# Will this change to a Trainium2 kernel pass its check?

The kernel runs 3 model parts in a row (qwen306, citri, f5) on the 8 cores of one Trainium2 chip. It is written with Tile and Bass and kept as a source tree under src/, which a build step joins into one file. The check builds it, runs it in the instruction-level simulator with the race detector on, and compares the outputs with a reference. The source before the change passes.

## The change

~~~diff
--- a/src/citri/config.py
+++ b/src/citri/config.py
@@ -7,6 +7,6 @@
 B_AT = (74, 72)
 POSITIONS = 640
 EPS = 1e-6
-WARM = {"halo": 7, "gelu": 8, "pool": (2, 4), "gate": (5, 6)}
+WARM = {"halo": 7, "gelu": 8, "down": 2, "pool": (2, 4), "gate": (5, 6)}
 EDGE = 52
 
--- a/src/citri/mix.py
+++ b/src/citri/mix.py
@@ -108,6 +108,7 @@
         for k0 in range(0, HT, 4):
             for i in range(3):
                 down(i, k0, k0 + 4)
+            warm(k, s, WARM["down"] if k0 < 8 else 0, 7)
         for i in range(3, CT):
             m = down(i)
         done = s.pe(m)
--- a/src/qwen306/qkv.py
+++ b/src/qwen306/qkv.py
@@ -16,6 +16,8 @@
         self.ws = {n: k.q[f"ws{n}"] for n, _, _ in QKV}
         self.pe_t, self.ev_t, self.pe_q, self.ev_q, self.roped, self.pe_r, self.ev_r, self.rstd, self.qk, self.ee, self.sums, self.head_r = ({} for _ in range(12))
     def step(self, t):
+        if t == 0:
+            warm(self.k, self.s, WARM_START, 5)
         if t == 1:
             self.project(0, "qk")
         if t < TILES:
@@ -37,8 +39,9 @@
             self.rope_tables(t - 2)
         if 3 <= t < TILES + 3:
             self.rotate(t - 3)
-        if t >= 4:
-            self.turn_heads(t - 4)
+        if t >= 5:
+            for i in (0, 1) if t == 5 else (t - 4,):
+                self.turn_heads(i)
     def turn_x(self, i):
         nc, q, s = self.k.nc, self.k.q, self.s
         bank = self.k.arena.bank16(TURN_X[i % 2])
~~~

## Review

No result has been printed yet. The change adds warm calls in the citri mix and the qwen306 qkv step, and delays turn_heads(0) by one step. This look reads src/qwen306/qkv.py to find what step writes and waits on.

~~~text
$ cat -n src/qwen306/qkv.py | sed -n '1,80p'
1	from concourse import mybir
2	from src.common.mm import chain, cols, turn_blocks
3	from src.common.warm import warm
4	from src.qwen306.config import D, EPS, HEAD, KT, SCALE, TILES, WARM_START
5	from src.qwen306.plan import QKV
6	ALU, ACT = mybir.AluOpType, mybir.ActivationFunctionType
7	STEPS = TILES + 4
8	EAGER = 2
9	TURN_X, TURN_HEADS, PROJECT = (0, 7), 1, (2, 3, 4)
10	class Qkv:
11	    def __init__(self, k, s):
12	        self.k, self.s, st = k, s, k.q["stat"]
13	        self.ssx, self.ex, self.rx, self.eex = (st[:, 8 * i : 8 * i + 8] for i in range(4))
14	        self.ssh = st[:, 32:56].rearrange("p (i h) -> p i h", h=3)
15	        self.w, self.scaled = {n: k.stream.use(s, f"w{n}")[0].t for n, _, _ in QKV}, {}
16	        self.ws = {n: k.q[f"ws{n}"] for n, _, _ in QKV}
17	        self.pe_t, self.ev_t, self.pe_q, self.ev_q, self.roped, self.pe_r, self.ev_r, self.rstd, self.qk, self.ee, self.sums, self.head_r = ({} for _ in range(12))
18	    def step(self, t):
19	        if t == 1:
20	            self.project(0, "qk")
21	        if t < TILES:
22	            self.turn_x(t)
23	        if t == 1:
24	            self.project(0, "v")
25	        if t == 0:
26	            self.ones = self.s.dve(self.k.nc.vector.memset(self.k.q["V"][:, :, 128:129], 1.0))
27	            self.scale_weights()
28	        if 2 <= t <= TILES:
29	            self.project(t - 1)
30	        if t == 1:
31	            self.gains()
32	        if t < TILES:
33	            self.row_stats(t)
34	        if 2 <= t < TILES + 2:
35	            self.normed(t - 2)
36	        if t in (2, 3):
37	            self.rope_tables(t - 2)
38	        if 3 <= t < TILES + 3:
39	            self.rotate(t - 3)
40	        if t >= 4:
41	            self.turn_heads(t - 4)
42	    def turn_x(self, i):
43	        nc, q, s = self.k.nc, self.k.q, self.s
44	        bank = self.k.arena.bank16(TURN_X[i % 2])
45	        s.pe.need(self.ev_t.get(i - 2))
46	        self.pe_t[i] = s.pe(turn_blocks(s, bank, [q[f"xin{i}"][:, kk::8] for kk in range(KT)]))
47	        s.dve.need(self.pe_t[i], self.pe_q.get(i - 4))
48	        out = q["xT"][:, i % 4]
49	        if i < EAGER:
50	            self.ev_t[i] = s.dve(nc.vector.tensor_tensor(out=out, in0=bank.rearrange("p (k n) -> p k n", k=KT), in1=q["ga"][:].unsqueeze(2).to_broadcast([128, KT, 128]), op=ALU.mult))
51	        else:
52	            self.ev_t[i] = s.dve(nc.vector.tensor_copy(out.rearrange("p k n -> p (k n)"), bank))
53	        if i == 0:
54	            warm(self.k, s, WARM_START, 5)
55	    def row_stats(self, i):
56	        nc, q, s = self.k.nc, self.k.q, self.s
57	        col = lambda ap: ap[:, i : i + 1]
58	        x, junk, who = q[f"xin{i}"][:], q[f"junkx{i % 2}"][:], (s.act, s.dve)[i % 2]
59	        who.need(self.rstd.get(i - 2))
60	        if i % 2:
61	            a = s.dve(nc.vector.scalar_tensor_tensor(out=junk, in0=x, scalar=1.0, in1=x, op0=ALU.mult, op1=ALU.mult, accum_out=col(self.ssx)))
62	        else:
63	            a = s.act(nc.scalar.activation(junk, x, ACT.Square, accum_out=col(self.ssx)))
64	        s.pool.need(a)
65	        a = s.pool(nc.gpsimd.tensor_scalar(out=col(self.ex), in0=col(self.ssx), scalar1=1.0 / D, scalar2=EPS, op0=ALU.mult, op1=ALU.add))
66	        s.pool.need(a)
67	        self.ee[i] = s.pool(nc.gpsimd.tensor_scalar(out=col(self.eex), in0=col(self.ex), scalar1=EPS, scalar2=None, op0=ALU.mult))
68	        self.rstd[i] = s.pool(nc.gpsimd.tensor_tensor(out=col(self.rx), in0=col(self.ex), in1=self.k.consts.minus_half[:], op=ALU.pow))
69	    def scale_weights(self):
70	        nc, q, s = self.k.nc, self.k.q, self.s
71	        for name, _, n in QKV:
72	            for kk in range(KT):
73	                w, ws, g = cols(self.w[name], kk, n), cols(self.ws[name], kk, n), q["ga"][:, kk : kk + 1]
74	                if name == "v":
75	                    m = s.act(nc.scalar.activation(ws, w, ACT.Copy, scale=g))
76	                else:
77	                    m = s.dve(nc.vector.tensor_scalar(out=ws, in0=w, scalar1=g, scalar2=None, op0=ALU.mult))
78	            self.scaled[name] = m
79	    def gains(self):
80	        k, s, gain = self.k, self.s, self.k.arena.bank(5)[:, 0:256]
~~~

step issues turn_x at line 22 and turn_heads at line 41; gains takes a view of bank 5 at line 80, and bank 7 is TURN_X's second bank. This look asks what turn_heads and rotate write, which slots they reuse per tile, and what project waits on.

~~~text
$ cat -n src/qwen306/qkv.py | sed -n '79,158p'
79	    def gains(self):
80	        k, s, gain = self.k, self.s, self.k.arena.bank(5)[:, 0:256]
81	        k.consts.turn_rows(s, 0, 6, ())
82	        for j, n in enumerate(("g_qn", "g_kn")):
83	            m = k.nc.tensor.matmul(cols(gain, j), *reversed(k.consts.bias_row(n, 0, 128)), start=True, stop=True)
84	        s.act.need(s.pe(m))
85	        self.gain = s.act(k.nc.scalar.copy(k.q["gain"][:], gain))
86	    def rope_tables(self, kind):
87	        nc, q, s = self.k.nc, self.k.q, self.s
88	        s.dve.need(self.gain)
89	        wide = lambda e: q["gain"][:, 128 * kind + e : 128 * kind + e + 64].unsqueeze(1).to_broadcast([128, 8, 64])
90	        for e in (0, 64):
91	            nc.vector.tensor_tensor(out=q["ropeA"][:, :, kind, e : e + 64], in0=q["cos"][:], in1=wide(e), op=ALU.mult)
92	        nc.vector.scalar_tensor_tensor(out=q["ropeB"][:, :, kind, 0:64], in0=q["sin"][:], scalar=-1.0, in1=wide(64), op0=ALU.mult, op1=ALU.mult)
93	        self.tables = s.dve(nc.vector.tensor_tensor(out=q["ropeB"][:, :, kind, 64:128], in0=q["sin"][:], in1=wide(0), op=ALU.mult))
94	        s.ends_at(self.tables, q["gain"], q["cos"], q["sin"])
95	    def project(self, i, names="qkv"):
96	        nc, q, s = self.k.nc, self.k.q, self.s
97	        acc, r = self.k.arena.bank(PROJECT[i % 3]), self.ssh[:, i, :]
98	        s.pe.need(self.ev_t[i], self.ev_q.get(i - 3))
99	        for name, at, n in QKV:
100	            if name not in names:
101	                continue
102	            s.pe.need(self.scaled[name] if i >= EAGER else None)
103	            w = self.w[name] if i < EAGER else self.ws[name]
104	            m = chain(s, acc[:, at : at + n], [(q["xT"][:, i % 4, kk, :], cols(w, kk, n)) for kk in range(KT)])
105	        if "v" not in names:
106	            return
107	        self.pe_q[i] = s.pe(m)
108	        s.act.need(self.pe_q[i], self.sums.get(i - 2))
109	        for h in range(3):
110	            sums = s.act(nc.scalar.activation(q["junk"][:, i % 2, 128 * h : 128 * h + 128], acc[:, 128 * h : 128 * h + 128], ACT.Square, accum_out=r[:, h : h + 1]))
111	        self.sums[i] = sums
112	        s.pool.need(sums, self.ee.get(i))
113	        m = s.pool(nc.gpsimd.tensor_scalar(out=r, in0=r, scalar1=1.0 / HEAD, scalar2=self.eex[:, i : i + 1], op0=ALU.mult, op1=ALU.add))
114	        s.pool.need(m)
115	        s.pool.need(s.pool(nc.gpsimd.tensor_tensor(out=r, in0=r, in1=self.k.consts.minus_half[:].to_broadcast([128, 3]), op=ALU.pow)))
116	        self.head_r[i] = s.pool(nc.gpsimd.tensor_scalar(out=r[:, 2:3], in0=r[:, 2:3], scalar1=SCALE, scalar2=None, op0=ALU.mult))
117	    def normed(self, i):
118	        nc, q, s = self.k.nc, self.k.q, self.s
119	        acc = self.k.arena.bank(PROJECT[i % 3])
120	        s.act.need(self.head_r[i], self.roped.get(i - 2))
121	        for h in range(3):
122	            cut = slice(128 * h, 128 * h + 128)
123	            self.qk[i] = s.act(nc.scalar.activation(q["qk"][:, i % 2, cut], acc[:, cut], ACT.Identity, scale=self.ssh[:, i, h : h + 1]))
124	        s.act.need(self.rstd[i])
125	        self.ev_q[i] = s.act(nc.scalar.activation(q["V"][:, i, 0:128], acc[:, 384:512], ACT.Identity, scale=self.rx[:, i : i + 1]))
126	    def rotate(self, i):
127	        nc, q, s = self.k.nc, self.k.q, self.s
128	        s.dve.need(self.tables, self.qk[i])
129	        qk, t1, t2, rop = (q[n][:, i % 2, :] for n in ("qk", "t1", "t2", "rop"))
130	        a, b = q["ropeA"][:, i], q["ropeB"][:, i]
131	        for h0, h1, kind in ((0, 2, 0), (2, 3, 1)):
132	            cut = lambda ap, c0, c1: ap.rearrange("p (h e) -> p h e", e=128)[:, h0:h1, c0:c1]
133	            wide = lambda ap, c0, c1: ap[:, kind : kind + 1, c0:c1].to_broadcast([128, h1 - h0, c1 - c0])
134	            nc.vector.tensor_tensor(out=cut(t1, 0, 128), in0=cut(qk, 0, 128), in1=wide(a, 0, 128), op=ALU.mult)
135	            nc.vector.tensor_tensor(out=cut(t2, 0, 64), in0=cut(qk, 64, 128), in1=wide(b, 0, 64), op=ALU.mult)
136	            m = s.dve(nc.vector.tensor_tensor(out=cut(t2, 64, 128), in0=cut(qk, 0, 64), in1=wide(b, 64, 128), op=ALU.mult))
137	        s.dve.need(m, self.pe_r.get(i - 2))
138	        self.roped[i] = s.dve(nc.vector.tensor_tensor(out=rop, in0=t1, in1=t2, op=ALU.add))
139	    def turn_heads(self, i):
140	        nc, q, s = self.k.nc, self.k.q, self.s
141	        bank = self.k.arena.bank16(TURN_HEADS)[:, 0:384]
142	        s.pe.need(self.roped[i], self.ev_r.get(i - 1))
143	        self.pe_r[i] = s.pe(turn_blocks(s, bank, [cols(q["rop"][:, i % 2, :], h) for h in range(3)]))
144	        mover, dst, src = s.act if i > 5 else s.dve, q["qkT"][:, :, 128 * i : 128 * i + 128], bank.rearrange("p (h n) -> p h n", h=3)
145	        mover.need(self.pe_r[i])
146	        self.ev_r[i] = mover(nc.scalar.copy(dst, src) if i > 5 else nc.vector.tensor_copy(dst, src))
147	    def close(self):
148	        q, s = self.k.q, self.s
149	        for name, _, _ in QKV:
150	            self.k.stream.free(s, f"w{name}", self.pe_q[7])
151	            s.ends_at(self.pe_q[7], self.ws[name])
152	        s.ends_at(self.ev_t[7], q["ga"])
153	        s.ends_at(self.ev_q[7], q["stat"])
154	        for i in range(TILES):
155	            s.ends_at(self.roped[i], q[f"xin{i}"])
156	        s.ends_at(self.pe_q[7], q["xT"])
157	        s.ends_at(self.roped[7], *(q[n] for n in ("qk", "ropeA", "ropeB", "t1", "t2", "junk", "junkx0", "junkx1")), self.k.consts.minus_half)
158	        s.ends_at(self.pe_r[7], q["rop"])
~~~

turn_heads sets pe_r at line 143 and rotate needs pe_r.get(i - 2) at line 137, with rop indexed by i % 2; rotate runs ahead of turn_heads in step. qkv.py line 3 imports warm from src/common/warm.py. This look asks what warm reads, writes and waits on.

~~~text
$ cat -n src/common/warm.py | sed -n '1,20p'
1	def warm(k, s, n, bank):
2	    if n:
3	        cols = k.arena.warm[:]
4	        for _ in range(n):
5	            m = k.nc.tensor.matmul(k.arena.bank(bank), cols[:, 0:128], cols, start=True, stop=True)
6	        s.ends_at(s.pe(m), k.arena.warm, k.arena.psum[bank // 2])
~~~

The hazards so far: the rop slot of rotate(2) at t 5, whose need finds no pe_r[0] if turn_heads(0) is issued later; PSUM bank 5 before turn_x; bank 7 in mix. This look asks where need, ends_at and the engine wrappers are defined.

~~~text
$ grep -rnE '^class |def (need|ends_at|__call__|wait|bank|bank16|at)\b' src
src/qwen306/attention.py:14:class Woven:
src/qwen306/qkv.py:10:class Qkv:
src/common/kit.py:7:class Kit:
src/common/arena.py:8:class Arena:
src/common/arena.py:16:    def at(self, name, shape, dtype, offset):
src/common/arena.py:26:    def bank(self, i):
src/common/arena.py:28:    def bank16(self, i):
src/common/stream.py:4:class Item:
src/common/stream.py:8:class Stream:
src/common/order.py:2:class Mark(NamedTuple):
src/common/order.py:5:class Lane:
src/common/order.py:8:    def __call__(self, inst):
src/common/order.py:12:    def need(self, *marks):
src/common/order.py:17:class Section:
src/common/order.py:35:    def ends_at(self, mark, *tensors):
src/common/consts.py:5:class Consts:
src/common/exchange.py:9:class Group:
src/common/attend.py:3:class Attention:
src/common/attend.py:39:    def bank(self, t):
src/build.py:43:class Module:
src/f5/attention.py:75:class Columns:
~~~

The change puts warm(k, s, n, 7) between rounds of down in the citri mix. This look asks which banks down writes, whether bank 7 is one of them, and who reads bank 7 there.

~~~text
$ cat -n src/citri/mix.py | sed -n '60,135p'
60	            for g in range(3):
61	                project(g, (0,), k0, k0 + 3)
62	        rest = rstd_diagonal(k, s, [t["sq"][:, i, :] for i in range(CT)], [sq[i // 3] for i in range(CT)], n, BACK, EPS, 3, t["rs"], t["diag"])
63	        next(rest)
64	        for g in range(2):
65	            up.append(s.pe(project(g, range(1, 4))))
66	        def bias(g):
67	            s.dve.need(up[g])
68	            added = ar.bank(4 + g)[:, 0 : 4 * n + 4].rearrange("p (k n) -> p k n", k=4)[:, :, n]
69	            return s.dve(nc.vector.tensor_tensor(out=t["bias"][:, 4 * g : 4 * g + 4], in0=added, in1=c.span(f"b_up{b}")[:, 4 * g : 4 * g + 4], op=ALU.add))
70	        biased = [bias(0)]
71	        rstd, m = spread(k, s, t["diag"], n, 3, next(rest))
72	        s.dve.need(m)
73	        spreaded = s.dve(nc.vector.tensor_copy(t["rstd"][:, 0:n], rstd))
74	        s.ends_at(spreaded, ar.psum[1])
75	        up.append(s.pe(project(2, range(1, 4))))
76	        warm(k, s, WARM["gelu"], 7)
77	        gelu, summed = [], []
78	        own = [(at, t["sums"][:, e]) for e, at in enumerate((slice(A_AT[b], A_AT[b] + 64), slice(B_AT[b], B_AT[b] + 16)))]
79	        def total(g):
80	            four = slice(4 * g, 4 * g + 4)
81	            s.dve.need(gelu[g])
82	            for at, sums in own:
83	                m = s.dve(nc.vector.tensor_reduce(out=sums[:, four], in_=t["hid"][:, four, at], axis=AX.X, op=ALU.add))
84	            s.dve.need(m)
85	            summed.append(s.dve(nc.vector.tensor_tensor(out=t["hid"][:, four, n], in0=own[0][1][:, four], in1=own[1][1][:, four], op=ALU.add)))
86	        for g in range(3):
87	            if g:
88	                biased.append(bias(g))
89	            pre, four = t[f"pre{g % 2}"][:, :, 0:n], lambda ap: ap.unsqueeze(1).to_broadcast([128, 4, n])
90	            s.dve.need(up[g], spreaded, gelu[g - 2] if g > 1 else None)
91	            m = s.dve(nc.vector.tensor_tensor(out=pre, in0=ar.bank(4 + g)[:, 0 : 4 * n + 4].rearrange("p (k n) -> p k n", k=4)[:, :, 0:n], in1=four(t["rstd"][:, 0:n]), op=ALU.mult))
92	            s.ends_at(m, ar.psum[(4 + g) // 2])
93	            s.dve.need(m, biased[g])
94	            m = s.dve(nc.vector.tensor_tensor(out=pre, in0=pre, in1=t["bias"][:, 4 * g : 4 * g + 4].unsqueeze(2).to_broadcast([128, 4, n]), op=ALU.add))
95	            s.act.need(m)
96	            gelu.append(s.act(nc.scalar.activation(t["hid"][:, 4 * g : 4 * g + 4, 0:n], pre, ACT.Gelu_apprx_tanh)))
97	            s.ends_at(gelu[g], t[f"pre{g % 2}"])
98	            if g:
99	                total(g - 1)
100	        s.ends_at(m, t["rstd"], t["bias"])
101	        total(2)
102	        downs = [k.stream.use(s, f"cdown{b}{j}") for j in range(3)]
103	        def down(i, k0=0, k1=HT):
104	            for kk in range(k0, k1, 4):
105	                s.pe.need(summed[kk // 4], downs[kk // 4][1])
106	            pairs = [(cols(blocks(downs[kk // 4][0].t, 4)[:, kk % 4, :], i), t["hid"][:, kk, 0 : n + 1]) for kk in range(k0, k1)]
107	            return chain(s, y_of(k, b, i, n + 1), pairs, first=not k0, more=k1 < HT)
108	        for k0 in range(0, HT, 4):
109	            for i in range(3):
110	                down(i, k0, k0 + 4)
111	        for i in range(3, CT):
112	            m = down(i)
113	        done = s.pe(m)
114	        s.dve.need(done)
115	        for bank, banks in ((ar.psum[0], 2), (ar.psum[1], 1)):
116	            got = bank[:, 0 : 512 * banks].rearrange("p (a n) -> p a n", n=512)[:, :, n :: n + 1][:, :, 0:2]
117	            out = t["part"][:].rearrange("p (h a) -> p a h", h=2)[:, 0:2] if banks == 2 else t["part"][:].rearrange("p (h a) -> p a h", h=2)[:, 2:3]
118	            pooled = s.dve(nc.vector.tensor_copy(out, got))
119	        for j in range(3):
120	            k.stream.free(s, f"cup{b}{j}", up[j])
121	            k.stream.free(s, f"cdown{b}{j}", done)
122	        s.ends_at(conv, *(xc if b else [t["xc0"]]), dg, c.cols16)
123	        s.ends_at(sq[1], t["cen"])
124	        s.ends_at(cen[1], t["mean"])
125	        s.ends_at(up[2], t["h"], t["sq"])
126	        s.ends_at(done, t["hid"])
127	        s.ends_at(pooled, t["part"], t["sums"], *ar.psum)
128	        s.ends_at(h[1], c.cols[1])
129	        s.ends_at(biased[2], c.cols[2])
~~~

warm issues n matmuls into the given bank on PE, reads the warm tile, and registers ends_at for it and for the PSUM pair; in mix, line 91 reads bank 6 for g 2 and line 127 ends all pairs with pooled. This look asks how order.py turns need and ends_at into semaphore waits.

~~~text
$ cat -n src/common/order.py | sed -n '1,70p'
1	from typing import NamedTuple
2	class Mark(NamedTuple):
3	    lane: object
4	    n: int
5	class Lane:
6	    def __init__(self, engine, sem):
7	        self.engine, self.sem, self.n, self.seen = engine, sem, 0, {}
8	    def __call__(self, inst):
9	        inst.then_inc(self.sem, 1)
10	        self.n += 1
11	        return Mark(self, self.n)
12	    def need(self, *marks):
13	        for m in marks:
14	            if m is not None and self.seen.get(m.lane, 0) < m.n:
15	                self.engine.wait_ge(m.lane.sem, m.n)
16	                self.seen[m.lane] = m.n
17	class Section:
18	    def __init__(self, kit, name):
19	        self.kit, self.name, nc = kit, name, kit.nc
20	        self.pe = Lane(nc.tensor, kit.sems["pe"])
21	        self.act = Lane(nc.scalar, kit.sems["act"])
22	        self.dve = Lane(nc.vector, kit.sems["dve"])
23	        self.pool = Lane(nc.gpsimd, kit.sems["pool"])
24	        self.sp = Lane(nc.sync, kit.sems["sp"])
25	        self.dmas, self.ends, self.done = {}, {}, {}
26	    def __enter__(self):
27	        self.guard = self.kit.tc.tile_critical(name=self.name, done=self.done)
28	        self.guard.__enter__()
29	        return self
30	    def dma(self, sem, out, in_, engine=None):
31	        lane = self.dmas.setdefault(id(sem), Lane(None, sem))
32	        (engine or self.kit.nc.sync).dma_start(out=out, in_=in_).then_inc(sem, 16)
33	        lane.n += 16
34	        return Mark(lane, lane.n)
35	    def ends_at(self, mark, *tensors):
36	        for t in tensors:
37	            self.ends[id(t)] = (t, mark)
38	    def __exit__(self, *exc):
39	        if exc[0] is None:
40	            for t, mark in self.ends.values():
41	                self.done.setdefault((mark.lane.sem, mark.n), []).append(t[:])
42	            for lane in (self.pe, self.act, self.dve, self.pool, self.sp, *self.dmas.values()):
43	                if lane.n:
44	                    self.done.setdefault((lane.sem, lane.n), [])
45	        return self.guard.__exit__(*exc)
~~~

warm writes bank 5 at t 0 in the changed step, ahead of turn_x(0). This look asks where qwen306 constructs Qkv and drives step, and whether other code between the steps reads or writes banks 1, 5 or 7 or the qkT tile that turn_heads fills.

~~~text
$ grep -rnE 'Qkv|STEPS|TILES|\.step\(|qkT|bank16|bank\(|ev_r|pe_r|"rop"' src/qwen306
src/qwen306/config.py:2:TILES = TOK // 128
src/qwen306/config.py:9:A_TILES, B_TILES = (3, 4, 5, 6), (7, 0, 1, 2)
src/qwen306/output.py:2:from src.qwen306.config import B_TILES
src/qwen306/output.py:12:            for j, tile in enumerate(B_TILES):
src/qwen306/mlp.py:23:            bank = ar.bank(2 * pair + j % 2)
src/qwen306/mlp.py:33:        sil, gate, up = q["sil"][:, j % 2, :], ar.bank(j % 2), ar.bank(2 + j % 2)
src/qwen306/mlp.py:56:        return chain(s, cols(k.arena.bank(bank), m8 - c0), pairs, [ready[kk // 4] for kk in range(k0, k1)], first=not k0, more=k1 < HT)
src/qwen306/mlp.py:96:            m = s.act(nc.scalar.copy(flat(part[:, at : at + c1 - c0, :]), ar.bank(bank)[:, 0 : 128 * (c1 - c0)]))
src/qwen306/mlp.py:111:            acc = ar.bank(bank)[:, 0 : 128 * (c1 - c0)]
src/qwen306/mlp.py:124:            m = turn_blocks(s, cols(ar.bank16(0), kk), [q["y0T"][:, kk, :]])
src/qwen306/mlp.py:127:        out = s.act(nc.scalar.copy(q["y0n"][:], ar.bank16(0)))
src/qwen306/plan.py:17:    "rop": (41472, [P, 2, 384], BF16),
src/qwen306/plan.py:22:    "qkT": (45568, [P, 3, 1024], BF16),
src/qwen306/attention.py:3:from src.qwen306.config import A_TILES, B_TILES
src/qwen306/attention.py:4:from src.qwen306.qkv import STEPS, Qkv
src/qwen306/attention.py:9:    if i in A_TILES:
src/qwen306/attention.py:12:    j = 16 * B_TILES.index(i)
src/qwen306/attention.py:23:            nc.tensor.matmul(acc[:, c0:c1], q["qkT"][:, h, 128 * i : 128 * i + 128], q["qkT"][:, 2, c0:c1], start=True, stop=c1 < n)
src/qwen306/attention.py:30:        keys = x.ev_r[ORDER[u // 2]]
src/qwen306/attention.py:32:            return ar.bank(7 * (u % 2)), (keys, exp.get(u - 2), x.ev_t[7])
src/qwen306/attention.py:33:        return ar.psum[u % 2], (keys, exp.get(u - 2), exp.get(u - 3), x.ev_r[7], x.ev_q[7], x.ev_q[6])
src/qwen306/attention.py:37:            self.s, self.x = s, Qkv(k, s)
src/qwen306/attention.py:39:            self.a = a = Attention(k, s, [i + 1 for i in ORDER], q, self.scores, self.collect, self.room, lambda u: u < 2 * EARLY or 7 in x.ev_r, lambda t: t in (3, 5), lambda kt: (x.ev_q[kt], x.ones), lambda: (a.exp[2 * EARLY - 1],))
src/qwen306/attention.py:41:            for t in range(STEPS):
src/qwen306/attention.py:44:                x.step(t)
src/qwen306/attention.py:48:            s.ends_at(a.score[15], q["qkT"], k.consts.mask)
src/qwen306/qkv.py:4:from src.qwen306.config import D, EPS, HEAD, KT, SCALE, TILES, WARM_START
src/qwen306/qkv.py:7:STEPS = TILES + 4
src/qwen306/qkv.py:10:class Qkv:
src/qwen306/qkv.py:17:        self.pe_t, self.ev_t, self.pe_q, self.ev_q, self.roped, self.pe_r, self.ev_r, self.rstd, self.qk, self.ee, self.sums, self.head_r = ({} for _ in range(12))
src/qwen306/qkv.py:21:        if t < TILES:
src/qwen306/qkv.py:28:        if 2 <= t <= TILES:
src/qwen306/qkv.py:32:        if t < TILES:
src/qwen306/qkv.py:34:        if 2 <= t < TILES + 2:
src/qwen306/qkv.py:38:        if 3 <= t < TILES + 3:
src/qwen306/qkv.py:44:        bank = self.k.arena.bank16(TURN_X[i % 2])
src/qwen306/qkv.py:80:        k, s, gain = self.k, self.s, self.k.arena.bank(5)[:, 0:256]
src/qwen306/qkv.py:97:        acc, r = self.k.arena.bank(PROJECT[i % 3]), self.ssh[:, i, :]
src/qwen306/qkv.py:119:        acc = self.k.arena.bank(PROJECT[i % 3])
src/qwen306/qkv.py:129:        qk, t1, t2, rop = (q[n][:, i % 2, :] for n in ("qk", "t1", "t2", "rop"))
(53 lines in all)
~~~

Lane.need drops a None mark at order.py line 14, so rotate(2) with no pe_r[0] yet would emit no wait for it. The grep shows attention.py line 30 indexing x.ev_r by tile number. This look asks when scores is called between steps, and whether that key exists then.

~~~text
$ cat -n src/qwen306/attention.py | sed -n '1,75p'
1	from src.common.attend import Attention
2	from src.common.order import Section
3	from src.qwen306.config import A_TILES, B_TILES
4	from src.qwen306.qkv import STEPS, Qkv
5	ORDER = (0, 1, 2, 7, 3, 6, 5, 4)
6	EARLY = 3
7	BESIDE = {9: 2, 10: 2, 11: 2}
8	def place_of(q, i):
9	    if i in A_TILES:
10	        j = 2 * (i - 3)
11	        return q["mixSA"][:, j : j + 2], 2
12	    j = 16 * B_TILES.index(i)
13	    return q["mixSB"][:, :, :, j : j + 16], 8
14	class Woven:
15	    def __init__(self, k):
16	        self.k = k
17	    def scores(self, u, acc):
18	        nc, q, c = self.k.nc, self.k.q, self.k.consts
19	        i, h = ORDER[u // 2], u % 2
20	        n = 128 * (i + 1)
21	        for c0 in range(0, n, 512):
22	            c1 = min(c0 + 512, n)
23	            nc.tensor.matmul(acc[:, c0:c1], q["qkT"][:, h, 128 * i : 128 * i + 128], q["qkT"][:, 2, c0:c1], start=True, stop=c1 < n)
24	        return nc.tensor.matmul(acc[:, n - 128 : n], c.ident[:], c.mask[:], start=False, stop=True)
25	    def collect(self, t, acc):
26	        dst, ns = place_of(self.k.q, ORDER[t])
27	        return self.s.act(self.k.nc.scalar.copy(dst, acc.rearrange("p (h s t) -> p s h t", h=2, s=ns)))
28	    def room(self, u):
29	        x, exp, ar = self.x, self.a.exp, self.k.arena
30	        keys = x.ev_r[ORDER[u // 2]]
31	        if u < 2 * EARLY:
32	            return ar.bank(7 * (u % 2)), (keys, exp.get(u - 2), x.ev_t[7])
33	        return ar.psum[u % 2], (keys, exp.get(u - 2), exp.get(u - 3), x.ev_r[7], x.ev_q[7], x.ev_q[6])
34	    def run(self):
35	        k, q = self.k, self.k.q
36	        with Section(k, "qwen_attention") as s:
37	            self.s, self.x = s, Qkv(k, s)
38	            x = self.x
39	            self.a = a = Attention(k, s, [i + 1 for i in ORDER], q, self.scores, self.collect, self.room, lambda u: u < 2 * EARLY or 7 in x.ev_r, lambda t: t in (3, 5), lambda kt: (x.ev_q[kt], x.ones), lambda: (a.exp[2 * EARLY - 1],))
40	            units = a.run()
41	            for t in range(STEPS):
42	                for _ in range(BESIDE.get(t, 0)):
43	                    next(units)
44	                x.step(t)
45	            x.close()
46	            for _ in units:
47	                pass
48	            s.ends_at(a.score[15], q["qkT"], k.consts.mask)
49	            s.ends_at(a.out[3], q["mixSB"])
50	            s.ends_at(a.out[7], q["mixSA"])
~~~

attention.py line 44 runs step after the units of lines 42-43, first at t 9, when ev_r[0] to ev_r[4] exist. WARM in src/citri/config.py has no down entry before the change, and the printed part of mix.py uses b, n and y_of, which are bound above line 60. This look asks what y_of and the section head of mix.py do, and how bank 7 is used there.

~~~text
$ cat -n src/citri/mix.py | sed -n '1,60p'
1	from concourse import mybir
2	from src.common.mm import blocks, chain, cols
3	from src.common.norm import rstd_diagonal, spread
4	from src.common.order import Section
5	from src.common.warm import warm
6	from src.citri.config import A_AT, B_AT, C, COLS, CT, EPS, HT, TAPS, WARM
7	from src.citri.halo import own_columns
8	ALU, ACT, AX = mybir.AluOpType, mybir.ActivationFunctionType, mybir.AxisListType
9	BACK = 1024.0 / C
10	def diagonals(k, s, b, part):
11	    for i in range(10 * part, 10 * part + 10):
12	        m = s.dve(k.nc.vector.tensor_scalar(out=k.t[f"dg{b}"][:, i, :], in0=k.consts.ident[:], scalar1=k.consts.col(f"taps{b}", i), scalar2=None, op0=ALU.mult))
13	    s.ends_at(m, k.t[f"dg{b}"], k.consts.cols[1], k.consts.ident)
14	def sums(k, x):
15	    x.all_gather((k.t["parts"][:], k.t["part"][:], "R p f -> S p R f"))
16	def y_of(k, b, i, n):
17	    at = (COLS[b] + 1) * (i // 3)
18	    return k.arena.bank(i % 3)[:, at : at + n]
19	def block(k, b):
20	    nc, t, c, ar = k.nc, k.t, k.consts, k.arena
21	    n, dg = COLS[b], k.t[f"dg{b}"]
22	    xc = [t[f"xc1{i}"] for i in range(CT)] if b else [t["xc0"][:, i, :] for i in range(CT)]
23	    part = lambda name: t[name][:, :, 0:n]
24	    part3 = lambda bank: bank[:, 0 : 3 * n].rearrange("p (k n) -> p k n", k=3)
25	    tap = c.where[f"taps{b}"][1]
26	    with Section(k, f"citri_mix{b}") as s:
27	        if b == 0:
28	            own = own_columns(k, s)
29	            warm(k, s, WARM["halo"], 4)
30	            s.pe.need(own)
31	        wide = lambda i: c.cols16[:, tap + i : tap + i + 1].to_broadcast([128, 128])
32	        m = chain(s, ar.bank(2)[:, 0:n], [(wide(j * CT + i), xc[i][:, j : j + n]) for i in range(CT) for j in range(TAPS)])
33	        s.act.need(s.pe(m))
34	        m = s.act(nc.scalar.activation(t["mean"][:, 0:n], ar.bank(2)[:, 0:n], ACT.Copy, scale=-1.0 / C))
35	        s.dve.need(m)
36	        s.dve(nc.vector.tensor_copy(t["h"][:, :, n : n + 1], c.span(f"b_a{b}").unsqueeze(2)))
37	        cen, sq, h = [], [], []
38	        gain = c.span(f"g_a{b}").unsqueeze(2).to_broadcast([128, CT, n])
39	        for g in range(2):
40	            u, three = part3(ar.bank(g)), slice(3 * g, 3 * g + 3)
41	            for i in range(3 * g, 3 * g + 3):
42	                m = chain(s, u[:, i - 3 * g, :], [(dg[:, j * CT + i, :], xc[i][:, j : j + n]) for j in range(TAPS)])
43	            conv = s.pe(m)
44	            s.dve.need(conv)
45	            cen.append(s.dve(nc.vector.tensor_tensor(out=part("cen")[:, three, :], in0=u, in1=t["mean"][:, 0:n].unsqueeze(1).to_broadcast([128, 3, n]), op=ALU.add)))
46	            s.act.need(cen[g])
47	            sq.append(s.act(nc.scalar.activation(part("sq")[:, three, :], part("cen")[:, three, :], ACT.Square)))
48	            s.dve.need(cen[g])
49	            h.append(s.dve(nc.vector.tensor_tensor(out=part("h")[:, three, :], in0=part("cen")[:, three, :], in1=gain[:, three, :], op=ALU.mult)))
50	        s.ends_at(cen[1], ar.psum[0])
51	        up = []
52	        items = [k.stream.use(s, f"cup{b}{g}") for g in range(3)]
53	        def project(g, tiles, k0=0, k1=CT):
54	            s.pe.need(items[g][1])
55	            for i in tiles:
56	                pairs = [(cols(blocks(items[g][0].t, CT)[:, kk, :], i), t["h"][:, kk, 0 : n + 1]) for kk in range(k0, k1)]
57	                m = chain(s, cols(ar.bank(4 + g), i, n + 1), pairs, [h[kk // 3] for kk in range(k0, k1)], first=not k0, more=k1 < CT)
58	            return m
59	        for k0 in (0, 3):
60	            for g in range(3):
~~~

Section enters tile_critical with a done table of semaphore values and tiles. This look asks which docs lines describe entry waits and done.

~~~text
$ grep -rnE 'tile_critical|done=' docs/trainium-docs/programming-models/02-tile.md
(library or docs, not printed)
~~~

mix.py lines 108-110 call down in rounds, and line 107 gives chain first=not k0 and more=k1 < HT, so that groups stay open across the added warm. chain keeps accumulation open in the banks of y_of, and the added warm starts groups in bank 7. This look asks what the PSUM page says on start, stop and groups held open in other banks.

~~~text
$ grep -rnE 'start=True|accumulation group|other bank|pending' docs/trainium-docs/memories/02-psum.md
(library or docs, not printed)
~~~

The psum page lines 14 and 169 make groups a matter of one bank and quadrant, so bank 7 does not touch banks 0 to 2. This look asks what 02-tile.md says around line 140 on entry waits.

~~~text
$ cat -n docs/trainium-docs/programming-models/02-tile.md | sed -n '116,162p'
(library or docs, not printed)
~~~

rop has two slots, and plan.py line 17 places slot 0 at 41472. 02-tile.md says that Tile adds no waits between instructions within a section body; with done=, an instruction of the body still waits for what came earlier on the tensors that it accesses. The question left is whether the run reports the unordered rop accesses.

## Verdict

1. The change adds a warm call to mix.py after each down round (with a count of 0 once k0 is 8), adds a warm in qkv.py before turn_x(0), and moves turn_heads(0) from step 4 to step 5.
2. Mix: warm writes bank 7, y_of (line 18) uses banks 0 to 2, and groups are per bank. Line 91 reads banks 4 to 6, and line 127 overwrites the pair 3 mark with pooled. Closed on those lines.
3. Bank 5 at t 0: gains writes it later on PE at t 1. With done=, Tile adds the waits for earlier work on the tensors that the body accesses. Closed.
4. Attention: its first unit is at t 9 (attention.py lines 7, 41-44), when ev_r[0] to ev_r[4] exist. No missing key and no cycle.
5. rop: rotate(2) and turn_heads(0) both use slot 0 (qkv.py lines 129, 143). Before, turn_heads(0) at t 4 set pe_r[0] and made DVE wait for it at line 145, ahead of rotate(2) at t 5; the need at line 137 then found it already seen. Now rotate(2) is emitted first, pe_r.get(0) is None, and order.py line 14 drops it.
6. Nothing else orders them: turn_heads(0) needs roped[0] on PE, not roped[2]. At t 5 PE's other needs ahead of it are ev_t[3], ev_t[4], ev_q[1] and the scaled marks; DVE's up to the write of rop are pe_t[5], pe_q[1], rstd[3], tables, qk[2] and its own m, and none of these marks comes from turn_heads(0). Tile adds no waits between the instructions of the body.
7. rotate(3) at t 6 finds pe_r[1], so slot 1 is safe. The DVE write and PE read of slot 0 are unordered: this weighs most and fires as a data race.

Forecast: data race.

## The check

~~~text
tile_stack_qwen306_citri_f5.py: 33 modules, 1904 lines
E   concourse.bass_interp.WorkerRaceCondition: Worker process crashed during simulation: 1 (exit code 1), 2 (exit code 1), 3 (exit code 1), 4 (exit code 1), 5 (exit code 1), 6 (exit code 1), 7 (exit code 1), 8 (exit code 1)
E   Worker 1 raised bass_rust.RaceCondition: Single-core race (core 0)
E   WRITE(timed_kernel/q_rop_130) without proper synchronization with prior op READ(timed_kernel/q_rop_130) which is PE instruction #180, but this WRITE is only synchronized with PE instructions through #155.
E   Prior Instruction I-823 :  PE Matmult out=[dt.bfloat16@pair0_set+1024:[[2048, 128], [1, 128]]] in=[dt.bfloat16@timed_kernel/ident_97_set:[[128, 128], [1, 128]], dt.bfloat16@timed_kernel/q_rop_130_set:[[768, 128], [1, 128]]] start_tensor_calc=True stop_tensor_calc=True is_transpose=True tile_size=(128, 128) tile_position=(0, 0)  layer=timed_kernel
E   Current Instruction I-822 : DVE TensorTensor wait:S[lane_dve]>=47 out=[dt.bfloat16@timed_kernel/q_rop_130_set:[[768, 128], [1, 384]]] in=[dt.bfloat16@timed_kernel/q_t1_128_set:[[768, 128], [1, 384]], dt.bfloat16@timed_kernel/q_t2_129_set:[[768, 128], [1, 384]]] op=AluOpType.add  update:S[lane_dve]++1 layer=timed_kernel
E   Prior READ AP: PhysicalAccessPattern(ap=[[768, 128], [1, 128]], offset=0, dtype=dt.bfloat16, dynamic_ap_info=None, memref='timed_kernel/q_rop_130', memsetref='timed_kernel/q_rop_130_set', shape_register=None, bass_ap=None)
E   Current WRITE AP: PhysicalAccessPattern(ap=[[768, 128], [1, 384]], offset=0, dtype=dt.bfloat16, dynamic_ap_info=None, memref='timed_kernel/q_rop_130', memsetref='timed_kernel/q_rop_130_set', shape_register=None, bass_ap=None)
E   Shadow view of prior READ:337
E   Shadow view of current WRITE:308
E   Prior Instruction Traceback:
E     File "test_sim_stack_qwen306_citri_f5.py", line 1161, in test_tile_stack_qwen306_citri_f5
E       _rtest()
E     File "test_sim_stack_qwen306_citri_f5.py", line 867, in test_tile_stack_qwen306_citri_f5
E       _ret = tile_stack_qwen306_citri_f5_kernel(tc, ins, outs)
E     File "src/main.py:12, in tile_stack_qwen306_citri_f5_kernel
E       schedule__run(common_kit__Kit(tc, ins, outs, stack))
E     File "src/schedule.py:31, in schedule__run
E       schedule__qwen(k)
E     File "src/schedule.py:42, in schedule__qwen
E       qwen306_attention__Woven(k).run()
E     File "src/qwen306/attention.py:44, in run
E       x.step(t)
E     File "src/qwen306/qkv.py:44, in step
E       self.turn_heads(i)
E     File "src/qwen306/qkv.py:146, in turn_heads
E       self.pe_r[i] = s.pe(common_mm__turn_blocks(s, bank, [common_mm__cols(q["rop"][:, i % 2, :], h) for h in range(3)]))
E     File "src/common/mm.py:15, in common_mm__turn_blocks
E       m = s.kit.nc.tensor.transpose(bank[0:rows, at : at + width], x, s.kit.consts.ident[0:width, 0:width])
E   Current Instruction Traceback:
E     File "test_sim_stack_qwen306_citri_f5.py", line 1161, in test_tile_stack_qwen306_citri_f5
E       _rtest()
E     File "test_sim_stack_qwen306_citri_f5.py", line 867, in test_tile_stack_qwen306_citri_f5
E       _ret = tile_stack_qwen306_citri_f5_kernel(tc, ins, outs)
E     File "src/main.py:12, in tile_stack_qwen306_citri_f5_kernel
E       schedule__run(common_kit__Kit(tc, ins, outs, stack))
E     File "src/schedule.py:31, in schedule__run
E       schedule__qwen(k)
E     File "src/schedule.py:42, in schedule__qwen
E       qwen306_attention__Woven(k).run()
E     File "src/qwen306/attention.py:44, in run
...
E     File "src/qwen306/qkv.py:141, in rotate
E       self.roped[i] = s.dve(nc.vector.tensor_tensor(out=rop, in0=t1, in1=t2, op=qwen306_qkv__ALU.add))
E   caused by RuntimeError: in instruction I-822: OpDebugInfo(OpDebugInfoData { op_name: None, tensorizer_id: None, filename: Some("tile_stack_qwen306_citri_f5.py"), lineno: Some(1017), bass_funcname: Some("qwen306_qkv__Qkv.rotate"), kernel_name: Some("test_tile_stack_qwen306_citri_f5:timed_kernel"), 
E   (The other workers' errors are in this exception's `raised`, and on stderr.)
1 failed
~~~

## Finding the cause

The run answered that the rop accesses are reported: a DVE write against PE reads. The question is whether issuing turn_heads(0) at step 5 ahead of rotate(2) restores the wait.

The message names the write of q_rop at offset 0 by DVE (qkv.py line 141, rotate) against the read by PE transposes (line 146, turn_heads), with the write synchronized with PE instructions through #155 while the read is #180. rop has two slots, i % 2, so rotate(2) overwrites what turn_heads(0) reads. The change to the last condition of step moved turn_heads(0) from t 4 to t 5, after rotate(2) in the same step. When rotate(2) is emitted, pe_r has no entry 0, so need(pe_r.get(0)) receives None and order.py line 14 emits no wait for it. The cure issues turn_heads(0) at t 5 before rotate(2), so that pe_r[0] exists. turn_heads(1) stays after rotate(2), and the pair stays in step 5.

~~~diff
--- a/src/qwen306/qkv.py
+++ b/src/qwen306/qkv.py
@@ -37,11 +37,12 @@
             self.normed(t - 2)
         if t in (2, 3):
             self.rope_tables(t - 2)
+        if t == 5:
+            self.turn_heads(0)
         if 3 <= t < TILES + 3:
             self.rotate(t - 3)
         if t >= 5:
-            for i in (0, 1) if t == 5 else (t - 4,):
-                self.turn_heads(i)
+            self.turn_heads(t - 4)
     def turn_x(self, i):
         nc, q, s = self.k.nc, self.k.q, self.s
         bank = self.k.arena.bank16(TURN_X[i % 2])
~~~

The check likely passes. rotate(2) waits for pe_r[0]; turn_heads(0) waits for roped[0] of step 3, so no cycle forms, and the added warm matmuls in banks 5 and 7 leave the results unchanged.

~~~text
tile_stack_qwen306_citri_f5.py: 33 modules, 1905 lines
Relative error of output 0 in the simulator: 3.041e-03
Relative error of output 1 in the simulator: 3.580e-03
Relative error of output 2 in the simulator: 4.435e-03
1 passed
~~~

The fix was run again with one part left out at a time (lines of the changed kernel):
- src/qwen306/qkv.py:40: needed; without it: E   KeyError: 0
- src/qwen306/qkv.py:43: needed; without it: E   concourse.bass_interp.WorkerRaceCondition: Worker process crashed during simulation: 1 (exit code 1), 2 (exit code 1), 3 (exit code 1), 4 (exit code 1), 5 (exit code 1), 6 (exit code 1), 7 (exit c

## Why

In src/qwen306/qkv.py, rotate(i) writes slot i % 2 of rop on DVE and turn_heads(i) reads it on PE. Before the change, turn_heads(0) at t 4 also made DVE wait for pe_r[0], at mover.need, ahead of rotate(2). The change emitted turn_heads(0) after rotate(2): that wait came too late, and pe_r.get(0) gave None, for which Lane.need emits nothing. The run raised RaceCondition, the write synchronized with PE only through #155, the read being #180. With turn_heads(0) before rotate(2) at t 5, the check passed. No run separates the two needs; by Lane.seen, the one in rotate(2) adds no wait there.

In the source before the change and in the version that passed, turn_heads(i - 2) was emitted before rotate(i) reused its rop slot; the change broke that for i = 2, and the race followed.

Read before the verdict: src/qwen306/qkv.py:1-80, src/qwen306/qkv.py:79-158, src/common/warm.py:1-20, src/citri/mix.py:60-135, src/common/order.py:1-70, src/qwen306/attention.py:1-75, src/citri/mix.py:1-60, docs/trainium-docs/programming-models/02-tile.md:116-162.
